# Will this change to a Trainium2 kernel pass its check?

The kernel runs 3 model parts in a row (bertl, olmo1, exaone) on the 8 cores of one Trainium2 chip. It is written with Tile and Bass and kept as a source tree under src/, which a build step joins into one file. The check builds it, runs it in the instruction-level simulator with the race detector on, and compares the outputs with a reference. The source before the change passes.

## The change

~~~diff
--- a/src/common/arena.py
+++ b/src/common/arena.py
@@ -127,6 +127,8 @@
     "gate3": (78336, [128, 4, 16], F32),
     "one_row": (67712, [1, 128], F32),
 }
+def share(k, a, b):
+    return k.span[a][0] < k.span[b][1] and k.span[b][0] < k.span[a][1]
 def place(k):
     nc = k.nc
     base = (nc.sbuf_base + 31) // 32 * 32
@@ -139,5 +141,6 @@
             for n in shape[1:]:
                 size *= n
             assert start + at + size <= end, name
+            k.span[name] = (start + at, start + at + size)
             k.t[name] = nc.alloc_sbuf_tensor_at(name, shape, dtype, offset=base + start + at)
 
--- a/src/common/kit.py
+++ b/src/common/kit.py
@@ -9,7 +9,7 @@
         self.tc, self.nc, self.ins, self.outs = tc, tc.nc, ins, outs
         self.pe, self.act, self.dve = tc.nc.tensor, tc.nc.scalar, tc.nc.vector
         self.pool, self.sp = tc.nc.gpsimd, tc.nc.sync
-        self.t, self.dram, self.named = {}, {}, {}
+        self.t, self.span, self.dram, self.named = {}, {}, {}, {}
     def sem(self, name):
         if name not in self.named:
             self.named[name] = self.tc.alloc_semaphore(name, fresh=name.startswith("r_"))
--- a/src/exaone/ffn.py
+++ b/src/exaone/ffn.py
@@ -1,5 +1,5 @@
 from src.common.banks import work
-from src.common.kit import ACT, ALU
+from src.common.kit import ACT, ALU, EXP_LN
 from src.common.stream import fetched, rows_view, slot
 from src.exaone import plan
 from src.order import base
@@ -20,6 +20,7 @@
     ps = k.bank[b][:, :128].rearrange("p (z i b) -> p z i b", z=2, i=4)
     k.act.wait_ge(k.ready[b], r + 1)
     k.act.activation(k.t["gate3"][:], ps[:, 0], ACT.Silu).then_inc(k.sem("e_gate"))
+    k.act.preload_act_table_set(EXP_LN)
     k.dve.wait_ge(k.sem("e_gate"), 1)
     k.dve.tensor_tensor(k.t["hid3"][:], k.t["gate3"][:], ps[:, 1], ALU.mult).then_inc(k.free[b])
 
--- a/src/exaone/project_out.py
+++ b/src/exaone/project_out.py
@@ -1,7 +1,7 @@
 from src.common.banks import emptied, filled, work
 from src.common.norms import rsqrt
 from src.common.exchange import ARRIVED, gather
-from src.common.kit import ACT, ALU, X, over_tiles, over_tokens
+from src.common.kit import ACT, ALU, EXP_LN, X, over_tiles, over_tokens
 from src.common.stream import fetched, rows_view, slot
 from src.exaone import plan
 from src.exaone.config import EPS, GA
@@ -57,6 +57,7 @@
     k.dve.tensor_tensor(t3[:], t3[:], over_tokens(k.t["e_vec"][:, gain : gain + 16], 16), ALU.mult).then_inc(k.sem("e_t3"))
     k.dve.wait_ge(k.sem("e_t3"), nth + 1)
 def sum_attention(k):
+    k.act.preload_act_table_set(EXP_LN)
     summed(k, "x31", k.t["o3e"], "r_e_o", 0)
 def sum_ffn(k):
     summed(k, "fin", k.t["d3e"], "r_e_d", 1)
--- a/src/exaone/query.py
+++ b/src/exaone/query.py
@@ -1,7 +1,7 @@
 from src.common.banks import emptied, filled, work
 from src.common.exchange import ARRIVED, gather
 from src.common.norms import rsqrt
-from src.common.kit import ACT, ALU, over_tiles
+from src.common.kit import ACT, ALU, EXP_LN, over_tiles
 from src.common.stream import fetched, rows_view, slot
 from src.exaone import plan
 from src.exaone.config import EPS
@@ -47,6 +47,7 @@
     k.pe.wait_ge(k.sem("e_sq"), 1)
     k.pe.wait_ge(k.free[b], r)
     k.pe.matmul(k.bank[b][:, :48], k.t["mean64"][:], k.t["qf_sq"][:], start=True, stop=True).then_inc(k.ready[b])
+    k.act.preload_act_table_set(EXP_LN)
     rsqrt(k, k.bank[b][:, :48], root[:, 0], root[:, 1], k.t["eps"][:, EPS : EPS + 1], (k.ready[b], r + 1), k.free[b], (k.free[b], r + 1), k.sem("e_root"))
     k.dve.wait_ge(k.sem("e_root"), 1)
     k.dve.tensor_tensor(qf, qf, root[:, 1], ALU.mult).then_inc(k.sem("e_qf"))
--- a/src/exaone/softmax.py
+++ b/src/exaone/softmax.py
@@ -1,5 +1,5 @@
 from src.common.banks import emptied, filled, half_words, hold, turn, work
-from src.common.kit import ACT, ALU, X
+from src.common.kit import ACT, ALU, EXP_LN, X
 from src.exaone.config import SCALE
 from src.order import base
 MAX, BIAS, SUM0, SUM1, NEW, TOTAL, INV = range(7)
@@ -25,6 +25,7 @@
     k.dve.wait_ge(k.sem("e_soft"), 1)
     k.dve.wait_ge(k.ready[new], rn + 1)
     k.dve.tensor_scalar(col(k, BIAS), col(k, MAX), k.bank[new][:64, :1], -SCALE, ALU.max, ALU.mult).then_inc(k.sem("e_soft"))
+    k.act.preload_act_table_set(EXP_LN)
     k.act.wait_ge(k.sem("e_soft"), 2)
     for z in range(2):
         b, r = hold(u + z)
--- a/src/olmo1/reduce.py
+++ b/src/olmo1/reduce.py
@@ -31,5 +31,6 @@
         copy = k.act.copy(out, src) if z == 0 else k.dve.tensor_copy(out, src)
         copy.then_inc(k.free[b])
         k.pool.wait_ge(*emptied(k, turn, u))
+    k.pool.sem_inc(k.sem(f"rows_own{t}"), 1)
     to_rank0(k, lambda rank: k.t[f"rows{t}"][16 * rank : 16 * rank + 16, :], dst, f"r_y1_{t}")
 
--- a/src/order.py
+++ b/src/order.py
@@ -16,8 +16,8 @@
 D = [[("down", t, n) for n in range(4)] for t in range(4)]
 LAST = [(z, 0, i) for i in range(8) for z in ("gate", "up")] + D[0] + D[1] + [("red", 0), ("hand_over",), *G[0], ("rows", 0), *G[1]]
 LAST += [("project",), G[2][0], ("head_norm",), G[2][1], ("rotate",), G[3][0], ("score",), G[3][1], ("red", 1), G[4][0], ("weights",), G[4][1], ("mix3",)]
-LAST += [*G[5], ("rows", 1), ("mixed",), ("o3",), *G[6], *G[7], D[2][0], ("x31",), D[2][1], ("x31_norm",), D[2][2], ("gu3",), D[2][3], ("d3",), *D[3][:3]]
-LAST += [("red", 2), D[3][3], ("rows", 2), ("fin",), ("fin_norm",), ("red", 3), ("rows", 3), ("fin_rows",)]
+LAST += [*G[5], ("rows", 1), ("mixed",), ("o3",), *G[6], *G[7], D[2][0], ("x31",), D[2][1], ("x31_norm",), D[2][2], ("gu3",), D[2][3], ("d3",), *D[3]]
+LAST += [("red", 2), ("rows", 2), ("fin",), ("fin_norm",), ("red", 3), ("rows", 3), ("fin_rows",)]
 ORDER = MIDDLE + LAST
 USES = {"scores": (1, 0, 0), "weigh": (0, 0, 0), "turned": (0, 1, 0), "mix": (0, 0, 1), "op": (1, 0, 0), "sum": (1, 0, 0), "mean": (0, 0, 1), "scale": (0, 0, 1)}
 USES |= {"keys": (0, 1, 0), "gate": (1, 0, 0), "up": (0, 0, 0), "down": (1, 0, 0), "red": (1, 0, 0), "rows": (0, 2, 0), "hand_over": (0, 0, 0)}
--- a/src/schedule.py
+++ b/src/schedule.py
@@ -45,12 +45,7 @@
     banks.place(k)
     pid = k.sp.partition_id()
     k.dram["y0"] = nc.dram_tensor("y0_rows_dram", [768, 1024], BF)
-    rows = [k.t[f"rows{t}"] for t in range(4)]
-    done = {(k.sem("r_y0"), AT_RANK0): [k.dram["y0"][:, :]], (k.sem("y0_own"), 16): [k.dram["y0"][:, :]], (k.sem("y2_done"), 1): [k.t["y2_rows"][:]]}
-    for t in range(4):
-        done[k.sem(f"r_y1_{t}"), AT_RANK0] = [rows[t][:]]
-    rest = [t[:] for n, t in k.t.items() if n != "y2_rows"]
-    with tc.tile_critical(name="layers", done=done | {(k.sem("end"), 1): rest + [k.psum[:]]}):
+    with tc.tile_critical(name="layers", done=finished(k)):
         body(k, pid)
     for arm in tc.SwitchCoreId([mybir.EngineType.SP], n=128):
         if arm.logical % CORES == 0:
@@ -58,7 +53,16 @@
             for t in range(4):
                 if t == 3:
                     nc.sync.dma_start(out=outs[2][:, :], in_=k.t["y2_rows"][:])
-                nc.sync.dma_start(out=outs[1][t * 128 : t * 128 + 128, :], in_=rows[t][:])
+                nc.sync.dma_start(out=outs[1][t * 128 : t * 128 + 128, :], in_=k.t[f"rows{t}"][:])
+def finished(k):
+    ends = {f"rows{t}": (k.sem(f"r_y1_{t}"), AT_RANK0) for t in range(4)} | {"y2_rows": (k.sem("y2_done"), 1)}
+    done = {(k.sem("r_y0"), AT_RANK0): [k.dram["y0"][:, :]], (k.sem("y0_own"), 16): [k.dram["y0"][:, :]], (k.sem("end"), 1): [k.psum[:]]}
+    for t in range(4):
+        done[k.sem(f"rows_own{t}"), 1] = [k.t[f"rows{t}"][:]]
+    for name, tensor in k.t.items():
+        end = ends.get(name) or next((ends[n] for n in ends if arena.share(k, n, name)), (k.sem("end"), 1))
+        done.setdefault(end, []).append(tensor[:])
+    return done
 def body(k, pid):
     constants.fetch(k)
     constants.fetch_rows(k, k.act, k.t["b_raw"], [b_tensors(k)[n] for n in B_VECTORS], "b_vec_in")
@@ -77,8 +81,8 @@
     b_loads.fetch_block_rows(k, pid)
     stream.issue(k, loads, 0, 2)
     b_loads.fetch_own_rows(k, pid)
-    stream.issue(k, loads, 2, 10)
-    for arrival, first, last in (("r_b_mix", 10, 21), ("r_o_n", 21, 26), ("r_o_h1", 26, len(loads))):
+    stream.issue(k, loads, 2, 8)
+    for arrival, first, last in (("r_b_mix", 8, 21), ("r_o_n", 21, 26), ("r_o_h1", 26, len(loads))):
         k.sp.wait_ge(k.sem(arrival), ARRIVED)
         stream.issue(k, loads, first, last)
 def bertl(k):
~~~

## Review

The diff adds an increment of rows_own{t} in src/olmo1/reduce.py just before to_rank0, and src/schedule.py now uses that semaphore at count 1 in finished(). This look reads src/olmo1/reduce.py from its start: which engines write the rows tiles, and what does the pool engine wait for before the new increment?

~~~text
$ cat -n src/olmo1/reduce.py | sed -n '1,40p'
1	from src.common.banks import emptied, filled, half_words, turn, work
2	from src.common.exchange import ARRIVED, give_credit, to_rank0
3	from src.common.kit import ALU
4	from src.order import base
5	def run(k, t):
6	    b, r = work(base("red", t))
7	    k.pe.wait_ge(k.sem(f"r_o_part{t}"), ARRIVED)
8	    k.pe.wait_ge(k.free[b], r)
9	    for m in range(16):
10	        mm = k.pe.matmul(k.bank[b][:, m * 16 : m * 16 + 16], k.t["recv"][:, t % 2, m * 128 : m * 128 + 128], k.tab["sum16"], start=True, stop=True)
11	    mm.then_inc(k.ready[b])
12	    k.dve.wait_ge(k.ready[b], r + 1)
13	    ps = k.bank[b][:, :256].rearrange("p (m c) -> p m c", m=16)
14	    k.dve.tensor_tensor(k.t["y1t"][:, t], ps, k.t["x2"][:, :, t * 16 : t * 16 + 16], ALU.add).then_inc(k.free[b])
15	    if t < 2:
16	        k.pool.wait_ge(*filled(k, work, base("red", t)))
17	        give_credit(k, f"r_o_credit{t}")
18	def rows(k, t):
19	    k.pe.wait_ge(*emptied(k, work, base("red", t)))
20	    dst = k.t[f"rows{t}"][:16, :]
21	    for z in range(2):
22	        u = base("rows", t, ring=1) + z
23	        b, r = turn(u)
24	        k.pe.wait_ge(k.free[b], r)
25	        for m in range(8):
26	            last = k.pe.transpose(half_words(k, b)[:16, m * 128 : m * 128 + 128], k.t["y1t"][:, t, 8 * z + m, :], k.tab["ident"])
27	        last.then_inc(k.ready[b])
28	        engine = (k.act, k.dve)[z]
29	        engine.wait_ge(*filled(k, turn, u))
30	        out, src = dst[:, z * 1024 : z * 1024 + 1024], half_words(k, b)[:16, :]
31	        copy = k.act.copy(out, src) if z == 0 else k.dve.tensor_copy(out, src)
32	        copy.then_inc(k.free[b])
33	        k.pool.wait_ge(*emptied(k, turn, u))
34	    to_rank0(k, lambda rank: k.t[f"rows{t}"][16 * rank : 16 * rank + 16, :], dst, f"r_y1_{t}")
~~~

The lines answer it: act and dve copy the halves into rows{t}, and pool waits emptied(k, turn, u) for both before to_rank0 at line 34. to_rank0 is imported at line 2 from src/common/exchange.py. This look reads that file: which cores get increments on r_y1_{t}, how large is ARRIVED, and which engine sends?

~~~text
$ cat -n src/common/exchange.py | sed -n '1,70p'
1	from concourse.replica_groups import get_cc_xor_peer_info
2	from src.common.kit import CORES, GROUPS
3	ARRIVED = 16
4	CREDIT = 16
5	SENT = 16 * 4
6	def route(logical):
7	    rank = logical % CORES
8	    return get_cc_xor_peer_info(logical, rank) if rank else None
9	AT_RANK0 = sum(route(r).peer_dma_mask.bit_count() for r in range(1, CORES))
10	def to_rank0(k, place, src, arrival):
11	    for arm in k.pool.switch_core_id(n=128):
12	        peer = route(arm.logical)
13	        if peer:
14	            k.pool.remote_dma(place(arm.logical % CORES), src, remote_sem=k.sem(arrival), local_sem=k.sem("rows_sent"), pid=peer.peer_pid,
15	                              routing_id=peer.peer_routing_id, dma_engine_mask=peer.peer_dma_mask)
16	            k.pool.sem_inc(k.sem(arrival), AT_RANK0)
17	PAIR = 16
18	def to_peer(k, out, src, arrival):
19	    for arm in k.pool.switch_core_id(n=128):
20	        peer = get_cc_xor_peer_info(arm.logical, 1)
21	        assert peer.peer_dma_mask.bit_count() == PAIR
22	        k.pool.remote_dma(out, src, remote_sem=k.sem(arrival), local_sem=k.sem("pair_sent"), pid=peer.peer_pid, routing_id=peer.peer_routing_id,
23	                          dma_engine_mask=peer.peer_dma_mask)
24	def rows_sent(k, sends):
25	    for arm in k.pool.switch_core_id(n=128):
26	        peer = route(arm.logical)
27	        if peer:
28	            k.pool.wait_ge(k.sem("rows_sent"), sends * peer.peer_dma_mask.bit_count())
29	def scatter(k, out, src, arrival, pattern, first=False, sent="sent"):
30	    return k.pool.remote_dma_broadcast_einops(out, src, remote_sem=k.sem(arrival), local_sem=k.sem(sent), rearrange=pattern,
31	                                              bir_kernel_barrier=GROUPS if first else None)
32	def gather(k, out, src, arrival, pattern, sent="sent"):
33	    return k.pool.remote_dma_broadcast_einops(out, src, remote_sem=k.sem(arrival), local_sem=k.sem(sent), repeat=pattern)
34	def give_credit(k, credit):
35	    return k.pool.remote_sem_update_broadcast(k.sem(credit), k.sem("credits_out"), replica_group_size=8)
~~~

On ranks other than 0 pool raises r_y1_{t} by AT_RANK0 itself, right after remote_dma; rank 0 takes r_y1_{t} from its peers, and its own rows are covered by rows_own{t}. Next is src/schedule.py around the hunk with finished: what does the old block tie to end and y2_done, and what follows the tile_critical block?

~~~text
$ cat -n src/schedule.py | sed -n '28,107p'
28	from src.olmo1 import down as o_down
29	from src.olmo1 import fold as o_fold
30	from src.olmo1 import gate_up as o_gate_up
31	from src.olmo1 import handoff as o_handoff
32	from src.olmo1 import loads as o_loads
33	from src.olmo1 import norm_m as o_norm_m
34	from src.olmo1 import oproj as o_oproj
35	from src.olmo1 import plan as o_plan
36	from src.olmo1 import qkv as o_qkv
37	from src.olmo1 import reduce as o_reduce
38	from src.olmo1 import trig as o_trig
39	from src.olmo1.config import tensors as o_tensors
40	from src.order import ORDER
41	def run(tc, ins, outs):
42	    k = Kit(tc, ins, outs)
43	    nc = tc.nc
44	    arena.place(k)
45	    banks.place(k)
46	    pid = k.sp.partition_id()
47	    k.dram["y0"] = nc.dram_tensor("y0_rows_dram", [768, 1024], BF)
48	    rows = [k.t[f"rows{t}"] for t in range(4)]
49	    done = {(k.sem("r_y0"), AT_RANK0): [k.dram["y0"][:, :]], (k.sem("y0_own"), 16): [k.dram["y0"][:, :]], (k.sem("y2_done"), 1): [k.t["y2_rows"][:]]}
50	    for t in range(4):
51	        done[k.sem(f"r_y1_{t}"), AT_RANK0] = [rows[t][:]]
52	    rest = [t[:] for n, t in k.t.items() if n != "y2_rows"]
53	    with tc.tile_critical(name="layers", done=done | {(k.sem("end"), 1): rest + [k.psum[:]]}):
54	        body(k, pid)
55	    for arm in tc.SwitchCoreId([mybir.EngineType.SP], n=128):
56	        if arm.logical % CORES == 0:
57	            nc.sync.dma_start(out=outs[0][:, :], in_=k.dram["y0"][:, :])
58	            for t in range(4):
59	                if t == 3:
60	                    nc.sync.dma_start(out=outs[2][:, :], in_=k.t["y2_rows"][:])
61	                nc.sync.dma_start(out=outs[1][t * 128 : t * 128 + 128, :], in_=rows[t][:])
62	def body(k, pid):
63	    constants.fetch(k)
64	    constants.fetch_rows(k, k.act, k.t["b_raw"], [b_tensors(k)[n] for n in B_VECTORS], "b_vec_in")
65	    k.pool.wait_ge(k.sem("full1"), 32)
66	    constants.fetch_rows(k, k.pool, k.t["o_raw"], [o_tensors(k)[n] for n in ("g_a", "g_m")], "o_vec_in")
67	    o_loads.fetch_small(k)
68	    e_loads.fetch_small(k)
69	    loads = b_loads.weight_loads(k) + o_loads.weight_loads(k, e_loads.keys(k)) + e_loads.weight_loads(k)
70	    stream_loads(k, loads, pid)
71	    bertl(k)
72	    olmo1(k)
73	    for step in ORDER:
74	        STEPS[step[0]](k, *step[1:])
75	    end(k)
76	def stream_loads(k, loads, pid):
77	    b_loads.fetch_block_rows(k, pid)
78	    stream.issue(k, loads, 0, 2)
79	    b_loads.fetch_own_rows(k, pid)
80	    stream.issue(k, loads, 2, 10)
81	    for arrival, first, last in (("r_b_mix", 10, 21), ("r_o_n", 21, 26), ("r_o_h1", 26, len(loads))):
82	        k.sp.wait_ge(k.sem(arrival), ARRIVED)
83	        stream.issue(k, loads, first, last)
84	def bertl(k):
85	    constants.make(k)
86	    b_turn_x.block_positions(k)
87	    b_qkv.project_qk(k)
88	    constants.to_columns(k, k.t["b_raw"], k.t["b_vec"], VEC_ROWS, "b_vec_in", 160, b_plan.T_VEC)
89	    b_qkv.project_v(k)
90	    b_qkv.copy_out(k)
91	    b_turn_x.own_positions(k)
92	    b_attention.run(k)
93	    b_oproj.exchange(k)
94	    constants.to_columns(k, k.t["o_raw"], k.t["o_vec"], 32, "o_vec_in", 32, o_plan.T_VEC)
95	    o_trig.run(k)
96	    e_setup.run(k)
97	    b_oproj.run(k)
98	    b_norm_a.run(k)
99	    o_fold.diagonals(k)
100	    for who in (OWN, PEER):
101	        b_ffn.up(k, who)
102	    for who in (PEER, OWN):
103	        b_ffn.down(k, who)
104	    for j in range(4, 8):
105	        e_keys.early(k, j)
106	    b_norm_m.run(k)
107	def olmo1(k):
~~~

Lines 41 to 61 show that the old block tied the tiles besides y2_rows, and psum, to end, and that the output reads follow it; they did not show who raises end or y2_done. Line 75 of src/schedule.py calls end(k). This look reads the rest of that file: what is waited for before end is raised?

~~~text
$ cat -n src/schedule.py | sed -n '107,185p'
107	def olmo1(k):
108	    o_handoff.run(k)
109	    b_rows.run(k)
110	    o_fold.run(k)
111	    o_qkv.run(k)
112	    b_rows.send(k)
113	STEPS = {"scores": o_attention.scores, "weigh": o_attention.weigh, "turned": o_attention.turned, "mix": o_attention.mix, "op": o_oproj.run}
114	STEPS |= {"sum": o_oproj.add_up, "mean": o_norm_m.mean, "scale": o_norm_m.scale, "keys": e_keys.run}
115	STEPS |= {"gate": o_gate_up.gate, "up": o_gate_up.up, "down": o_down.run, "red": o_reduce.run, "rows": o_reduce.rows}
116	STEPS |= {"hand_over": e_query.hand_over, "project": e_query.project, "head_norm": e_query.head_norm, "rotate": e_query.rotate}
117	STEPS |= {"score": e_softmax.score, "weights": e_softmax.weights, "mix3": e_values.mix, "mixed": e_values.mixed}
118	STEPS |= {"o3": e_out.attention_part, "x31": e_out.sum_attention, "x31_norm": e_out.after_attention, "gu3": e_ffn.run}
119	STEPS |= {"d3": e_out.ffn_part, "fin": e_out.sum_ffn, "fin_norm": e_final.run, "fin_rows": e_final.rows}
120	def end(k):
121	    k.pool.wait_ge(k.sem("sent"), SENT + 16 * 3)
122	    k.pool.wait_ge(k.sem("credits_out"), 32)
123	    for t in range(4):
124	        k.pool.wait_ge(k.sem(f"o_mid_sent{t}"), 16)
125	        k.pool.wait_ge(k.sem(f"o_sent{t}"), 16)
126	    k.pool.wait_ge(k.sem("pair_sent"), 32)
127	    rows_sent(k, 5)
128	    k.pool.sem_inc(k.sem("end"), 1)
~~~

The end function at lines 120 to 128 raises end by 1 from pool after the sent waits; y2_done is not raised there. The stream hunk moves loads 8 and 9 behind the r_b_mix wait. Which functions define weight_loads, issue, fetched and slot, which places use r_b_mix, and where do EXP_LN, preload_act_table_set, y2_done and rows_own stand in src?

~~~text
$ grep -rnE 'def (weight_loads|issue|fetched|slot)\b|r_b_mix|EXP_LN|preload_act_table|y2_done|rows_own|\bfetched\(k, b_|d3e"|part_t|y2_rows' src
src/olmo1/loads.py:6:def weight_loads(k, keys):
src/bertl/norm_m.py:5:from src.common.kit import ACT, ALU, EXP_LN, over_tiles
src/bertl/norm_m.py:8:    k.act.preload_act_table_set(EXP_LN)
src/bertl/loads.py:6:def weight_loads(k):
src/bertl/oproj.py:12:    scatter(k, k.t["mixr"][:], k.t["mix"][:].rearrange("p s j t c -> p s (j t c)"), "r_b_mix", "R p S f -> S p R f", first=True)
src/bertl/oproj.py:22:            k.pe.wait_ge(k.sem("r_b_mix"), ARRIVED)
src/schedule.py:49:    done = {(k.sem("r_y0"), AT_RANK0): [k.dram["y0"][:, :]], (k.sem("y0_own"), 16): [k.dram["y0"][:, :]], (k.sem("y2_done"), 1): [k.t["y2_rows"][:]]}
src/schedule.py:52:    rest = [t[:] for n, t in k.t.items() if n != "y2_rows"]
src/schedule.py:60:                    nc.sync.dma_start(out=outs[2][:, :], in_=k.t["y2_rows"][:])
src/schedule.py:81:    for arrival, first, last in (("r_b_mix", 10, 21), ("r_o_n", 21, 26), ("r_o_h1", 26, len(loads))):
src/common/kit.py:6:EXP_LN = "natural_log_exp_and_others"
src/common/arena.py:111:    "d3e": (61440, [128, 8, 256], BF),
src/common/arena.py:126:    "y2_rows": (68608, [16, 2048], BF),
src/common/stream.py:5:def slot(k, n):
src/common/stream.py:7:def fetched(k, engine, n):
src/common/stream.py:15:def issue(k, loads, first, last):
src/common/constants.py:2:from src.common.kit import EXP_LN
src/common/constants.py:14:    k.act.preload_act_table_set(EXP_LN)
src/exaone/final.py:21:        out, src = k.t["y2_rows"][:, z * 1024 : z * 1024 + 1024], half_words(k, b)[:16, :]
src/exaone/final.py:26:    k.pool.sem_inc(k.sem("y2_done"), 1)
src/exaone/project_out.py:30:    part(k, "d3", k.t["hid3"], 4, plan.N_DOWN, k.t["d3m"], k.t["d3e"], "r_e_d")
src/exaone/project_out.py:62:    summed(k, "fin", k.t["d3e"], "r_e_d", 1)
src/exaone/loads.py:19:def weight_loads(k):
~~~

The grep found y2_done raised by pool at src/exaone/final.py:26, r_b_mix sent at src/bertl/oproj.py:12, and y2_rows at 68608 and d3e at 61440 in src/common/arena.py. finished() assigns completion by overlapping spans there. Which tiles share bytes with rows0 to rows3 and y2_rows, and where do the tiles used late lie?

~~~text
$ cat -n src/common/arena.py | sed -n '67,144p'
67	    "trig_raw": (58112, [128, 2, 4, 2, 64], BF),
68	    "fsum": (60416, [128, 2, 96], F32),
69	    "stat2": (50688, [128, 3, 8], F32),
70	    "part_o0": (16384, [128, 2048], BF),
71	    "part_o1": (8192, [128, 2048], BF),
72	    "recv_o0": (39936, [128, 2048], BF),
73	    "recv_o1": (44032, [128, 2048], BF),
74	    "recv_o2": (61440, [128, 2048], BF),
75	    "recv_o3": (65536, [128, 2048], BF),
76	    "ht": (0, [128, 2, 8, 16, 32], BF),
77	    "hid2": (16384, [128, 8, 256], BF),
78	    "gate": (20480, [128, 2, 256], F32),
79	    "recv": (22528, [128, 2, 2048], BF),
80	    "part": (30720, [128, 2048], BF),
81	    "x2": (35840, [128, 16, 64], F32),
82	    "c2": (53248, [128, 2, 16, 32], F32),
83	    "sq2": (57344, [128, 2, 16, 32], BF),
84	    "hb": (59392, [128, 2, 16, 32], BF),
85	    "mix2": (48128, [128, 2, 512], BF),
86	    "y1t": (51200, [128, 4, 16, 16], BF),
87	    "rows0": (53248, [128, 2048], BF),
88	    "rows1": (57344, [128, 2048], BF),
89	    "rows2": (0, [128, 2048], BF),
90	    "rows3": (4096, [128, 2048], BF),
91	    "kt": (61440, [128, 8, 1024], BF),
92	    "ones_g": (77824, [128, 128], F32),
93	}
94	EXAONE = {
95	    "dup": (61440, [128, 2, 3, 128], F32),
96	    "cs_raw": (64512, [1, 2, 32], BF),
97	    "cs": (64640, [1, 2, 128], F32),
98	    "e_raw": (65664, [32, 128], BF),
99	    "gain_raw": (65920, [2, 2, 64], BF),
100	    "turn_sin": (66176, [128, 3, 128], F32),
101	    "x3e": (39936, [128, 8, 256], BF),
102	    "o3e": (44032, [128, 8, 256], BF),
103	    "qf": (48128, [128, 3, 16], F32),
104	    "qf_sq": (48320, [128, 48], F32),
105	    "root3": (48512, [128, 2, 48], F32),
106	    "qr": (48896, [128, 5, 16], BF),
107	    "qp": (49056, [128, 8, 4, 16], BF),
108	    "stat3": (50688, [64, 8], F32),
109	    "prod": (50816, [64, 4, 16], F32),
110	    "vn": (51072, [16, 64], BF),
111	    "d3e": (61440, [128, 8, 256], BF),
112	    "p3": (65536, [64, 1024], BF),
113	    "pt3": (67584, [128, 8, 64], BF),
114	    "diag": (68608, [64, 16, 64], F32),
115	    "mix3": (72704, [64, 64], F32),
116	    "mix3e": (72960, [64, 4, 64], BF),
117	    "mt3": (73472, [128, 2, 16], BF),
118	    "sq3": (73536, [128, 16, 16], F32),
119	    "part3": (74560, [128, 16], F32),
120	    "t3": (74624, [128, 16, 16], F32),
121	    "x31": (75648, [128, 16, 16], F32),
122	    "x31b": (76672, [128, 16, 16], BF),
123	    "o3m": (77184, [128, 256], BF),
124	    "d3m": (65536, [128, 256], BF),
125	    "y2": (66048, [128, 16, 16], BF),
126	    "y2_rows": (68608, [16, 2048], BF),
127	    "gate3": (78336, [128, 4, 16], F32),
128	    "one_row": (67712, [1, 128], F32),
129	}
130	def place(k):
131	    nc = k.nc
132	    base = (nc.sbuf_base + 31) // 32 * 32
133	    slab = nc.alloc_sbuf_tensor("slab", [128, END // 4], F32)
134	    areas = [(CONST, RING, CONSTANTS), (WORK, END, BERTL), (WORK, END, OLMO1), (WORK, END, EXAONE)]
135	    areas.append((RING, WORK, {f"slot{i}": (i * SLOT, [128, SLOT // 2], BF) for i in range(SLOTS)}))
136	    for start, end, plan in areas:
137	        for name, (at, shape, dtype) in plan.items():
138	            size = SIZE[dtype]
139	            for n in shape[1:]:
140	                size *= n
141	            assert start + at + size <= end, name
142	            k.t[name] = nc.alloc_sbuf_tensor_at(name, shape, dtype, offset=base + start + at)
~~~

Arena lines 76 to 126 place rows2 and rows3 inside ht, rows0 over c2, rows1 over sq2 and hb, and y2_rows inside kt and diag; the EXAONE table puts no tile at 53248 to 61440 or below 39936. The order hunk moves the last down step before red 2. How does src/order.py number bank uses, and where do down, red and rows now stand?

~~~text
$ cat -n src/order.py | sed -n '1,50p'
1	from src.olmo1 import plan
2	def attention():
3	    ops = [("op", t, n) for t in range(2) for n in range(4)]
4	    out = []
5	    for i in range(13):
6	        out += [("scores", i)] * (i < 8) + [("weigh", i - 1)] * (1 <= i < 9) + [("turned", i - 3)] * (3 <= i < 11)
7	        if i == 8:
8	            out += [("mix", 0, 0), ("mix", 0, 1)]
9	        out += ops[2 * (i - 9) : 2 * (i - 8)] if i > 8 else []
10	    return out + [("mix", 1, 0), ("mix", 1, 1)]
11	def ops(t):
12	    return [("op", t, n) for n in range(4)]
13	MIDDLE = attention() + ops(2) + ops(3) + [("sum", 0), ("sum", 1), ("mean", 0), ("scale", 0)]
14	MIDDLE += [("sum", 2), ("sum", 3), ("mean", 1), ("keys", 0), ("keys", 1), ("scale", 1), ("keys", 2), ("keys", 3)]
15	G = [[(z, 1, i) for z in ("gate", "up")] for i in range(8)]
16	D = [[("down", t, n) for n in range(4)] for t in range(4)]
17	LAST = [(z, 0, i) for i in range(8) for z in ("gate", "up")] + D[0] + D[1] + [("red", 0), ("hand_over",), *G[0], ("rows", 0), *G[1]]
18	LAST += [("project",), G[2][0], ("head_norm",), G[2][1], ("rotate",), G[3][0], ("score",), G[3][1], ("red", 1), G[4][0], ("weights",), G[4][1], ("mix3",)]
19	LAST += [*G[5], ("rows", 1), ("mixed",), ("o3",), *G[6], *G[7], D[2][0], ("x31",), D[2][1], ("x31_norm",), D[2][2], ("gu3",), D[2][3], ("d3",), *D[3][:3]]
20	LAST += [("red", 2), D[3][3], ("rows", 2), ("fin",), ("fin_norm",), ("red", 3), ("rows", 3), ("fin_rows",)]
21	ORDER = MIDDLE + LAST
22	USES = {"scores": (1, 0, 0), "weigh": (0, 0, 0), "turned": (0, 1, 0), "mix": (0, 0, 1), "op": (1, 0, 0), "sum": (1, 0, 0), "mean": (0, 0, 1), "scale": (0, 0, 1)}
23	USES |= {"keys": (0, 1, 0), "gate": (1, 0, 0), "up": (0, 0, 0), "down": (1, 0, 0), "red": (1, 0, 0), "rows": (0, 2, 0), "hand_over": (0, 0, 0)}
24	USES |= {"project": (2, 0, 0), "head_norm": (1, 0, 0), "rotate": (1, 0, 0), "score": (1, 0, 2), "weights": (0, 1, 0), "mix3": (1, 0, 2), "mixed": (1, 0, 0)}
25	USES |= {"o3": (1, 0, 0), "x31": (1, 0, 0), "x31_norm": (1, 0, 0), "gu3": (1, 0, 0), "d3": (1, 0, 0), "fin": (1, 0, 0), "fin_norm": (1, 0, 0), "fin_rows": (0, 2, 0)}
26	BASE = {}
27	_at = (plan.W_END, plan.T_END, plan.L_END)
28	for _step in ORDER:
29	    BASE[_step] = _at
30	    _at = tuple(x + y for x, y in zip(_at, USES[_step[0]]))
31	def base(*step, ring=0):
32	    return BASE[step][ring]
~~~

The arena lines put rows2 and rows3 within ht, and part and recv at 30720 and 22528. The schedule's STEPS maps down to o_down.run; line 28 of src/schedule.py imports down from src/olmo1 as o_down. Which waits guard part and recv in each down step, and which credit or sent count does pool wait for before it sends?

~~~text
$ cat -n src/olmo1/down.py | sed -n '1,50p'
1	from src.common.banks import emptied, work
2	from src.common.exchange import CREDIT, SENT, scatter
3	from src.common.stream import fetched, rows_view, slot
4	from src.olmo1 import plan
5	from src.order import base
6	def run(k, t, n):
7	    b, r = work(base("down", t, n))
8	    k.pe.wait_ge(k.free[b], r)
9	    for kk in range(8):
10	        if n == 0 and t % 2 == 0:
11	            k.pe.wait_ge(*emptied(k, work, base("gate", t // 2, kk)))
12	        if n == 0 and kk % 2 == 0:
13	            fetched(k, k.pe, plan.N_DOWN + kk // 2)
14	        w = rows_view(slot(k, plan.N_DOWN + kk // 2), 2, 2048)
15	        mm = k.pe.matmul(k.bank[b], k.t["hid2"][:, kk, t % 2 * 128 : t % 2 * 128 + 128], w[:, kk % 2, n * 512 : n * 512 + 512], start=kk == 0, stop=kk == 7)
16	    mm.then_inc(k.ready[b])
17	    engine = (k.act, k.dve)[n % 2]
18	    engine.wait_ge(k.ready[b], r + 1)
19	    if t >= 1 and n < 2:
20	        engine.wait_ge(k.sem(f"o_sent{t - 1}"), 16)
21	    dst = k.t["part"][:, n * 512 : n * 512 + 512]
22	    copy = k.act.copy(dst, k.bank[b]) if n % 2 == 0 else k.dve.tensor_copy(dst, k.bank[b])
23	    copy.then_inc(k.free[b])
24	    if n == 3:
25	        send(k, t)
26	def send(k, t):
27	    for n in range(4):
28	        k.pool.wait_ge(*emptied(k, work, base("down", t, n)))
29	    if t == 0:
30	        k.pool.wait_ge(k.sem("sent"), SENT)
31	    if t >= 2:
32	        k.pool.wait_ge(k.sem(f"r_o_credit{t - 2}"), CREDIT)
33	    scatter(k, k.t["recv"][:, t % 2, :], k.t["part"][:], f"r_o_part{t}", "R (S c) f -> S (R c) f", sent=f"o_sent{t}")
~~~

src/olmo1/down.py shows D[3] reads hid2, not ht; its send waits r_o_credit1, given at red 1, ahead of it in both orders, and lands in recv half 1, while red 2 reads half 0. ORDER supplies the bank numbers. Next from the diff is the stream split: which load numbers does each fetched call wait for?

~~~text
$ grep -rnE 'fetched\(|^\s*N_[A-Z0-9_, ]+ *=|SLOTS *=|freed\(|used\(|k\.sem\(f"(slot|full|free|used)|k\.used|loads\.append|return \[|out \+= \[' src
src/olmo1/down.py:13:            fetched(k, k.pe, plan.N_DOWN + kk // 2)
src/olmo1/plan.py:11:N_QKV = before.N_END
src/olmo1/plan.py:12:N_KEYS = N_QKV + 3
src/olmo1/plan.py:13:N_O = N_KEYS + 2
src/olmo1/plan.py:14:N_GU = N_O + 1
src/olmo1/plan.py:15:N_DOWN = N_GU + 8
src/olmo1/plan.py:16:N_END = N_DOWN + 4
src/olmo1/fold.py:14:        fetched(k, k.pe, plan.N_QKV + z)
src/olmo1/gate_up.py:16:    fetched(k, k.pe, n)
src/olmo1/oproj.py:10:        fetched(k, k.pe, plan.N_O)
src/bertl/plan.py:21:N_QK, N_V, N_O, N_UP, N_DOWN = 0, 1, 2, 4, 8
src/bertl/plan.py:22:N_END = N_DOWN + 4
src/bertl/ffn.py:12:        fetched(k, k.pe, plan.N_UP + q)
src/bertl/ffn.py:44:            fetched(k, k.pe, plan.N_DOWN + q)
src/bertl/qkv.py:15:    fetched(k, k.pe, plan.N_QK)
src/bertl/qkv.py:25:    fetched(k, k.pe, plan.N_V)
src/bertl/oproj.py:16:        fetched(k, k.pe, plan.N_O + i)
src/common/banks.py:13:    k.free = [k.sem(f"free{b}") for b in range(8)]
src/common/stream.py:7:def fetched(k, engine, n):
src/common/stream.py:8:    engine.wait_ge(k.sem(f"full{n % SLOTS}"), 32 * (n // SLOTS + 1))
src/common/stream.py:20:            k.sp.dma_start(out=view, in_=src).then_inc(k.sem(f"full{n % SLOTS}"), 16)
src/order.py:6:        out += [("scores", i)] * (i < 8) + [("weigh", i - 1)] * (1 <= i < 9) + [("turned", i - 3)] * (3 <= i < 11)
src/order.py:8:            out += [("mix", 0, 0), ("mix", 0, 1)]
src/order.py:12:    return [("op", t, n) for n in range(4)]
src/exaone/query.py:18:    fetched(k, k.pe, plan.N_Q)
src/exaone/query.py:19:    fetched(k, k.pe, plan.N_KV)
src/exaone/values.py:15:        fetched(k, k.pe, plan.N_V + z)
src/exaone/project_out.py:14:        fetched(k, k.pe, n + i)
src/exaone/plan.py:5:N_Q = before.N_END
src/exaone/plan.py:6:N_KV = N_Q + 1
src/exaone/plan.py:7:N_V = N_KV + 1
src/exaone/plan.py:8:N_O = N_V + 2
src/exaone/plan.py:9:N_GU = N_O + 1
src/exaone/plan.py:10:N_DOWN = N_GU + 4
src/exaone/plan.py:11:N_END = N_DOWN + 2
src/exaone/ffn.py:13:            fetched(k, k.pe, n)
src/exaone/keys.py:17:    fetched(k, k.pe, before.N_KEYS + j // 4)
src/build.py:152:        return [x.decode() for x in lines]
~~~

Loads 8 to 11 are the bertl down weights (src/bertl/plan.py:21-22, src/bertl/ffn.py:44); project_qk and project_v, ahead of the r_b_mix exchange, fetch loads 0 and 1, and oproj fetches 2 and 3, so 8 and 9 gate nothing before it. Open is finished(): where does the library turn the done map of tile_critical into waits for later readers?

~~~text
$ grep -rnE 'tile_critical|critical.*done|done.*critical|done\.items|done: |done=|def preload_act_table_set' lib/concourse
(library or docs, not printed)
~~~

The grep pointed to the signature of tile_critical with the done parameter at lib/concourse/tile_rust.pyi:849-854. Which instructions wait on a done entry, what holds for a tensor listed under two entries or overlapping another, and what must have completed when the semaphore reaches its count?

~~~text
$ cat -n lib/concourse/tile_rust.pyi | sed -n '845,924p'
(library or docs, not printed)
~~~

The stub at lines 849 to 855 shows that done maps a semaphore and count to a list of access patterns and does not state its rules, so the question of doubled or overlapping tensors stands. Do the pages in docs/ say which later instructions wait on an entry, and how tensors listed twice or overlapping are treated?

~~~text
$ grep -rnE 'done=|`done`|tile_critical.*done|done.*tile_critical' docs
(library or docs, not printed)
~~~

docs/trainium-docs/programming-models/02-tile.md:147 answers the doubled case: a tile under several keys counts as finished once all keys are reached. The matched lines did not show how an overlapping tensor is treated. Unread are src/common/banks.py apart from line 13, arena lines 1 to 66, src/exaone/final.py apart from lines 21 and 26, and the body of rsqrt. Does the changed kernel pass its check?

## Verdict

1. finished() frees the row outputs from end, which waits for the sends (schedule.py:120-128). On rank 0, r_y1_t counts the peers' rows (exchange.py:9-16), not its own. Those are covered by rows_own{t}, raised after pool's emptied waits for the act and dve halves (reduce.py:28-33). The Tile page says a tile under several keys needs all of them.
2. Other ranks raise r_y1_t while the send may still read rows{t}. Line 56 gives output reads to rank 0 alone, and the EXAONE table and the OLMO1 lines printed (67 to 93) show no later tile over rows0 to rows3. BERTL tiles and the OLMO1 lines above 67 were not read; likely dead by then.
3. y2_rows keeps its key y2_done (schedule.py:49), raised by pool (final.py:26). Its preceding waits were not read: open, likely sound.
4. The last down step moves before red 2. It needs r_o_credit1, given by red 1, which is earlier in both orders; it fills recv half 1, while red 2 reads half 0. It reads hid2 at 16384, clear of rows2 at 0 to 4096. Bank numbers are recomputed from ORDER.
5. Loads 8 and 9 wait for r_b_mix. They are down weights; the exchange's producers fetch 0 and 1, oproj fetches 2 and 3. No cycle is seen; slot release was not read.
6. The preload calls in the diff name a table set and no tile; rsqrt's functions were not read, so a wrong table stays open but unlikely.
The rank 0 rows weigh most, and they are covered.

Forecast: passes.

## The check

~~~text
tile_stack_bertl_olmo1_exaone.py: 47 modules, 1804 lines
Relative error of output 0 in the simulator: 3.034e-03
Relative error of output 1 in the simulator: 5.762e-03
Relative error of output 2 in the simulator: 8.779e-03
1 passed
~~~

## What the pass rests on

The changed kernel passed with relative errors of 3.034e-03, 5.762e-03 and 8.779e-03. The rows_own{t} keys look like the main guard on rank 0's own rows. Line 147 of the Tile page 02-tile.md spoke of a key listed without tiles. What do lines 135 to 165 say about such a key?

~~~text
$ cat -n docs/trainium-docs/programming-models/02-tile.md | sed -n '133,166p'
(library or docs, not printed)
~~~

Line 147 of 02-tile.md speaks of a semaphore listed in a done= map without tiles, and line 157 says that a listed semaphore is counted until the context closes; by line 147, a tile that several keys name has finished once each of those keys is reached. Removing the rows tile from its key would therefore leave r_y1_t alone. Does the page say whether waits needed inside SwitchCoreId arms stay there or move before the branch?

~~~text
$ grep -rnE 'SwitchCoreId|before the branch|before the switch|waits? .*\barms?\b' docs/trainium-docs/programming-models/02-tile.md
(library or docs, not printed)
~~~

Line 155 says that, with done=, what an engine has to wait for past its first branch in the body is waited for ahead of that branch; the lines did not show where waits of arms after the section stand. The smallest removal keeps each rows_own{t} key listed and counted but empties its tile list, so the peers' r_y1_t is the remaining key of rows{t} itself. Does the run on rank 0 then report an unordered read?

The rows_own{t} key orders the output DMA on SP after the act and dve copies of rank 0's own 16 partitions of rows{t}. r_y1_t counts on rank 0 the sends of ranks 1 to 7 and says nothing of those copies; end no longer covers the tile. With the tile off the key, the read of rows0 on worker 1 should be unordered with the copies at src/olmo1/reduce.py line 31, and the race detector should report a data race, unless SP waits for y2_done ahead of that read.

~~~diff
--- a/src/schedule.py
+++ b/src/schedule.py
@@ -58,7 +58,7 @@
     ends = {f"rows{t}": (k.sem(f"r_y1_{t}"), AT_RANK0) for t in range(4)} | {"y2_rows": (k.sem("y2_done"), 1)}
     done = {(k.sem("r_y0"), AT_RANK0): [k.dram["y0"][:, :]], (k.sem("y0_own"), 16): [k.dram["y0"][:, :]], (k.sem("end"), 1): [k.psum[:]]}
     for t in range(4):
-        done[k.sem(f"rows_own{t}"), 1] = [k.t[f"rows{t}"][:]]
+        done[k.sem(f"rows_own{t}"), 1] = []
     for name, tensor in k.t.items():
         end = ends.get(name) or next((ends[n] for n in ends if arena.share(k, n, name)), (k.sem("end"), 1))
         done.setdefault(end, []).append(tensor[:])
~~~

Data race: the race detector should stop worker 1 with RaceCondition between the SP output DMA that reads rows0 (or rows1 or rows2) and the act or dve copy at src/olmo1/reduce.py line 31.

~~~text
tile_stack_bertl_olmo1_exaone.py: 47 modules, 1804 lines
E   concourse.bass_interp.WorkerRaceCondition: Worker process crashed during simulation: 1 (exit code 1)
E   Worker 1 raised bass_rust.RaceCondition: Single-core race (core 0)
E   READ(timed_kernel/rows1_170) without proper synchronization with prior op WRITE(timed_kernel/rows1_170) which is Activation instruction #181, but this READ is only synchronized with Activation instructions through #180. The current op is SDMA packets on HWDGE queue of SP (qSPDynamicHW) engines 0,1,2,3,4,5,6,7,8,9,10,11,12,13,14,15 (#93 on engine 0).
E   Prior Instruction I-4775 : ACT TensorCopy wait:S[ready4]>=22 out=[dt.bfloat16@timed_kernel/rows1_170_set:[[2048, 16], [1, 1024]]] in=[dt.bfloat16@psum_set+4096:[[8192, 16], [1, 1024]]]  update:S[free4]++1 layer=timed_kernel
E   Current Instruction I-6752 :  SP DMACopy wait:S[r_y1_1]>=80 out=[dt.bfloat16@out_1_set+262144:[[2048, 128], [1, 2048]]] in=[dt.bfloat16@timed_kernel/rows1_170_set:[[2048, 128], [1, 2048]]] queue=qSPDynamicHW mode=Copy oob_is_err=True cce_op=AluOpType.bypass single_packet=False ant_dge_precooked=True  update:S[DMAHW2_88]+=16 layer=timed_kernel
E   Prior WRITE AP: PhysicalAccessPattern(ap=[[2048, 16], [1, 1024]], offset=0, dtype=dt.bfloat16, dynamic_ap_info=None, memref='timed_kernel/rows1_170', memsetref='timed_kernel/rows1_170_set', shape_register=None, bass_ap=None)
E   Current READ AP: PhysicalAccessPattern(ap=[[2048, 128], [1, 2048]], offset=0, dtype=dt.bfloat16, dynamic_ap_info=None, memref='timed_kernel/rows1_170', memsetref='timed_kernel/rows1_170_set', shape_register=None, bass_ap=None)
E   Shadow view of prior WRITE:2030
E   Shadow view of current READ:2059
E   Prior Instruction Traceback:
E     File "test_sim_stack_bertl_olmo1_exaone.py", line 1161, in test_tile_stack_bertl_olmo1_exaone
E       _rtest()
E     File "test_sim_stack_bertl_olmo1_exaone.py", line 867, in test_tile_stack_bertl_olmo1_exaone
E       _ret = tile_stack_bertl_olmo1_exaone_kernel(tc, ins, outs)
E     File "src/main.py:6, in tile_stack_bertl_olmo1_exaone_kernel
E       schedule__run(tc, ins, outs)
E     File "src/schedule.py:49, in schedule__run
E       schedule__body(k, pid)
E     File "src/schedule.py:78, in schedule__body
E       schedule__STEPS[step[0]](k, *step[1:])
E     File "src/olmo1/reduce.py:31, in olmo1_reduce__rows
E       copy = k.act.copy(out, src) if z == 0 else k.dve.tensor_copy(out, src)
E   Current Instruction Traceback:
E     File "test_sim_stack_bertl_olmo1_exaone.py", line 1161, in test_tile_stack_bertl_olmo1_exaone
E       _rtest()
E     File "test_sim_stack_bertl_olmo1_exaone.py", line 867, in test_tile_stack_bertl_olmo1_exaone
E       _ret = tile_stack_bertl_olmo1_exaone_kernel(tc, ins, outs)
E     File "src/main.py:6, in tile_stack_bertl_olmo1_exaone_kernel
E       schedule__run(tc, ins, outs)
E     File "src/schedule.py:56, in schedule__run
E       nc.sync.dma_start(out=outs[1][t * 128 : t * 128 + 128, :], in_=k.t[f"rows{t}"][:])
E   caused by RuntimeError: in instruction I-6752: OpDebugInfo(OpDebugInfoData { op_name: None, tensorizer_id: None, filename: Some("tile_stack_bertl_olmo1_exaone.py"), lineno: Some(1721), bass_funcname: Some("schedule__run"), kernel_name: Some("test_tile_stack_bertl_olmo1_exaone:timed_kernel"), 
1 failed
~~~

## Why

In src/schedule.py, finished() takes the rows tiles off end and lists each rows{t} under both r_y1_{t} and rows_own{t}. On rank 0, r_y1_{t} counts the peers' sends; pool raises rows_own{t} after its emptied waits for the act and dve copies in src/olmo1/reduce.py. The changed kernel passed. With the tiles taken off the rows_own keys, the race detector stopped worker 1: the SP output read of rows1, waiting for r_y1_1>=80, was unordered with the Activation copy at line 31 of reduce.py. The runs do not isolate the down-step move, the load split, the table preloads or the overlap rule in finished().

Here, rank 0's output read of rows1 held when a key raised after its own copies, end before the change or rows_own1 after it, stood beside r_y1_1, and failed with r_y1_1 alone.

Read before the verdict: src/olmo1/reduce.py:1-40, src/common/exchange.py:1-70, src/schedule.py:28-107, src/schedule.py:107-185, src/common/arena.py:67-144, src/order.py:1-50, src/olmo1/down.py:1-50, lib/concourse/tile_rust.pyi:845-924.
